# Will this change to a Trainium2 kernel pass its check?

The kernel runs 3 model parts in a row (nemotron, olmoe, olmo) on the 8 cores of one Trainium2 chip. It is written with Tile and Bass and kept as a source tree under src/, which a build step joins into one file. The check builds it, runs it in the instruction-level simulator with the race detector on, and compares the outputs with a reference. The source before the change passes.

## The change

~~~diff
--- a/src/nemotron/down.py
+++ b/src/nemotron/down.py
@@ -18,44 +18,50 @@
     if k % 2:
         return L.nc.scalar.activation(out=out, in_=ps, func=ACT.Copy, scale=scale)
     return times(L.nc, out, ps, scale)
-def products(L, banks, columns):
+def products(L, banks, columns, i):
+    for ps, column in zip(banks, columns):
+        L.nc.tensor.matmul(
+            ps[:], lhsT=L.hid[i][:, 0:NEXT_T], rhs=tile_of(L, i, column), start=i == 0, stop=i == FF_T - 1
+        )
+def products_below(L, banks, qs, i):
+    for ps, q in zip(banks, qs):
+        for h in range(2):
+            L.nc.tensor.matmul(
+                ps[64 * h : 64 * (h + 1), :], lhsT=L.hid[i][:, NEXT_T:T], rhs=tile_of(L, i, below_columns(h, q)),
+                start=i == 0, stop=i == FF_T - 1,
+            )
+def send_next(L):
+    tile, columns = L.sb.part.tile, range(0, NEXT_D, 512)
+    part = tile([NEXT_T, NEXT_D], BF16, "part_next")
+    L.part_below = tile([NEXT_T, 3, 512], BF16, "part_below")
+    L.part_right = tile([NEXT_T, 1024], BF16, "part_right")
+    banks, below = [L.ps("down") for _ in columns], [L.ps("down") for _ in range(2)]
     for i in range(FF_T):
-        for ps, column in zip(banks, columns):
-            L.nc.tensor.matmul(
-                ps[:], lhsT=L.hid[i][:, 0:NEXT_T], rhs=tile_of(L, i, column), start=i == 0, stop=i == FF_T - 1
-            )
-def products_below(L, banks, qs):
-    for i in range(FF_T):
-        for ps, q in zip(banks, qs):
-            for h in range(2):
-                L.nc.tensor.matmul(
-                    ps[64 * h : 64 * (h + 1), :], lhsT=L.hid[i][:, NEXT_T:T], rhs=tile_of(L, i, below_columns(h, q)),
-                    start=i == 0, stop=i == FF_T - 1,
-                )
-def send_next(L):
-    part, columns = L.sb.part.tile([NEXT_T, NEXT_D], BF16, "part_next"), range(0, NEXT_D, 512)
-    banks = [L.ps("down") for _ in columns]
-    products(L, banks, columns)
+        products(L, banks, columns, i)
+        if i < FF_T - 1:
+            products_below(L, below, (0, 1), i)
     for k, ps in enumerate(banks):
         move_out(L, k, by_columns(part)[:, k], ps[:], L.rstd_rows[:, 0:1])
     scatter_rows(L, L.parts[:], part[:])
     load_fourth(L, L.xchg.sent(L.parts))
-    L.part_below = L.sb.part.tile([NEXT_T, 3, 512], BF16, "part_below")
-    L.part_right = L.sb.part.tile([NEXT_T, 1024], BF16, "part_right")
-def below(L, qs):
-    banks = [L.ps("down") for _ in qs]
-    products_below(L, banks, qs)
-    for q, ps in zip(qs, banks):
+    products_below(L, below, (0, 1), FF_T - 1)
+    for q, ps in enumerate(below):
         move_out(L, q, L.part_below[:, q], ps[:], L.rstd_rows[:, 1:2])
-def right(L):
-    columns = (NEXT_D, NEXT_D + 512)
-    banks = [L.ps("down") for _ in columns]
-    products(L, banks, columns)
-    for k, ps in enumerate(banks):
-        move_out(L, k, by_columns(L.part_right)[:, k], ps[:], L.rstd_rows[:, 0:1])
-    scatter_rows(L, L.parts_right[:], L.part_right[:])
-def send_below(L):
-    below(L, (2,))
-    flat = lambda tile: tile[:].rearrange("p q c -> p (q c)")
-    L.xchg.scatter(flat(L.parts_below), flat(L.part_below), "R (h S a) f -> S (R h a) f", sizes={"h": 2})
+class Rest:
+    def __init__(self, L):
+        self.L, self.right, self.below = L, [L.ps("down") for _ in range(2)], [L.ps("down")]
+    def add_right(self, tiles):
+        for i in tiles:
+            products(self.L, self.right, (NEXT_D, NEXT_D + 512), i)
+    def add_below(self, tiles):
+        for i in tiles:
+            products_below(self.L, self.below, (2,), i)
+    def send(self):
+        L = self.L
+        for k, ps in enumerate(self.right):
+            move_out(L, k, by_columns(L.part_right)[:, k], ps[:], L.rstd_rows[:, 0:1])
+        scatter_rows(L, L.parts_right[:], L.part_right[:])
+        move_out(L, 1, L.part_below[:, 2], self.below[0][:], L.rstd_rows[:, 1:2])
+        flat = lambda tile: tile[:].rearrange("p q c -> p (q c)")
+        L.xchg.scatter(flat(L.parts_below), flat(L.part_below), "R (h S a) f -> S (R h a) f", sizes={"h": 2})
 
--- a/src/nemotron/plan.py
+++ b/src/nemotron/plan.py
@@ -26,6 +26,6 @@
     "kk": 7, "z": (5, 6, 4), "zv": 2, "kr": 2, "vp": 3, "gt": (1, 7, 3, 3),
     "s": (1, 0, 7), "pT": (1, 0, 7), "o": (5, 6, 3), "cb": 4,
     "gb2": 3, "x2": (3, 4, 6), "sums": 5, "x2_rows": (7, 0), "tot": 7,
-    "up": (0, 1, 2, 5, 6), "down": (3, 4, 7, 6, 0, 1, 2, 5, 7), "c_own": 4, "sum": (4, 7, 6, 0), "late_sum": (5, 6, 7),
+    "up": (0, 1, 2, 5, 6), "down": (3, 4, 7, 6, 0, 1, 6, 7, 0), "c_own": 2, "sum": (3, 4, 5, 2), "late_sum": (5, 6, 7),
 }
 
--- a/src/olmoe/attend.py
+++ b/src/olmoe/attend.py
@@ -9,11 +9,11 @@
 def make_room(L):
     L.st_every = L.sb.make.tile([N_CORES, 2 * T], F32, "st_every")
     return (L.st_every,)
-def attend(L):
+def start(L):
     load_rest(L)
     transpose_x(L)
     input_rms(L)
-    keep_warm(L, 3)
+def attend(L):
     L.ps_qk, L.ps_v = L.ps("qk", [T, 2, DC]), L.ps("v", [T, DC])
     L.st = L.sb.work.tile([T, 2], F32, "st")
     project(L, L.ps_qk[:, 0], "w_q")
--- a/src/schedule.py
+++ b/src/schedule.py
@@ -30,7 +30,6 @@
 from src.olmoe.overflow import overflow
 from src.olmoe.plan import BANKS as E_BANKS
 from src.olmoe.rows import TRANSFERS, make_room, rows, share
-WARM_X = 8
 WARM_X2 = 10
 def run(p):
     n = Layer(p, "nemotron", p.outs[0], N_BANKS, warm_cols=128)
@@ -61,16 +60,20 @@
     with n.xchg.block("sum", room, n_down.TRANSFERS + 1, own_sends=True):
         n_down.send_next(n)
         n_finish.own_centers(n, e.ownsel)
+        n_finish.open_next(n)
+        rest = n_down.Rest(n)
+        rest.add_right(range(3))
         enter("n.finish")
-        n_down.below(n, (0, 1))
-        n_finish.open_next(n)
         n_finish.sum_next(n, e.x, e.rowsel)
         e_loads.load_ahead(e)
         e_prepare.spread_input_gain(e)
-        n_down.right(n)
-        n_down.send_below(n)
-        keep_warm(e, WARM_X)
+        rest.add_right(range(3, 6))
+        rest.add_below(range(6))
         enter("e.attend")
+        e_attend.start(e)
+        rest.add_right(range(6, 9))
+        rest.add_below(range(6, 9))
+        rest.send()
         e_attend.attend(e)
 def olmoe(enter, n, e, o):
     n_finish.store_next(n, e.x)
~~~

## Review

The diff reassigns PSUM banks in the "down", "c_own" and "sum" entries of src/nemotron/plan.py and interleaves matmul accumulation in src/nemotron/down.py. This look at plan.py asks which banks every nemotron name uses.

~~~text
$ cat -n src/nemotron/plan.py | sed -n '1,40p'
1	from src.common.arena import LOW, MID, R1, R2, R3, SIDE, Span
2	from src.common.base import KIB
3	AREAS = {
4	    "w_up": Span(LOW, 54 * KIB, "n.start", "n.up"),
5	    "w_qkv": Span(SIDE, 30 * KIB, "n.start", "n.attend"),
6	    "w_o": Span(R3, 18 * KIB, "n.start", "n.project"),
7	    "w_down": Span(MID, 54 * KIB, "n.up", "n.down"),
8	    "x": Span(R2, 12 * KIB, "n.start", "n.attend"),
9	    "u": Span(LOW + 54 * KIB, 9984, "n.attend", "n.attend"),
10	    "work": Span(MID, 54 * KIB, "n.start", "n.project"),
11	    "mix_all": Span(MID + 54 * KIB, 9216, "n.attend", "n.project"),
12	    "x2_all": Span(LOW + 54 * KIB, 9216, "n.project", "n.up"),
13	    "norm2": Span(SIDE, 16 * KIB, "n.project", "n.up"),
14	    "tail": Span(SIDE + 24 * KIB, 8 * KIB, "n.project", "n.finish"),
15	    "part": Span(MID + 54 * KIB, 9216, "n.down", "n.finish"),
16	    "recv": Span(R3, 4096, "n.down", "n.finish"),
17	    "recv_late": Span(R2 + 6144, 5120, "n.down", "e.late"),
18	    "x2_rows": Span(R2, 6144, "n.project", "e.late"),
19	    "x_rows": Span(MID + 8 * KIB, 4096, "n.finish", "n.finish"),
20	    "late_rows": Span(R3 + 4096, 5120, "e.late", "e.finish"),
21	    "keep": Span(R1, 4096, "n.start", "e.late"),
22	}
23	BANKS = {
24	    "warm": 7, "warm_x": 6, "warm_mix": 2, "warm_x2": 6,
25	    "c_row": 6, "xT": (0, 1, 2, 3, 4, 5, 6), "b_a": 7, "tabs": 3, "rstd": 3, "rep": (0, 4),
26	    "kk": 7, "z": (5, 6, 4), "zv": 2, "kr": 2, "vp": 3, "gt": (1, 7, 3, 3),
27	    "s": (1, 0, 7), "pT": (1, 0, 7), "o": (5, 6, 3), "cb": 4,
28	    "gb2": 3, "x2": (3, 4, 6), "sums": 5, "x2_rows": (7, 0), "tot": 7,
29	    "up": (0, 1, 2, 5, 6), "down": (3, 4, 7, 6, 0, 1, 2, 5, 7), "c_own": 4, "sum": (4, 7, 6, 0), "late_sum": (5, 6, 7),
30	}
~~~

Lines 7, 15 and 19 of src/nemotron/plan.py give w_down a span ending at n.down, part one ending at n.finish, and x_rows a place inside MID; "down" now lists nine turns. Line 1 imports Span from src.common.arena. What does the end phase of a span do, and does it release tiles or wait for later readers?

~~~text
$ cat -n src/common/arena.py | sed -n '1,75p'
1	from collections import Counter
2	from contextlib import contextmanager
3	from itertools import combinations
4	from types import SimpleNamespace
5	from typing import NamedTuple
6	from src.common.base import BF16, F32, KIB, bytes_of
7	from src.common.stages import STAGES
8	SBUF_BYTES = 212832
9	BANK_BYTES = 2 * KIB
10	LOW = 0
11	MID = 64 * KIB
12	SIDE = 128 * KIB
13	R0 = 160 * KIB
14	R1 = R0 + 2560
15	R2 = R1 + 4096
16	R3 = R2 + 12288
17	R4 = R3 + 9216
18	R5 = R4 + 9216
19	R6 = R5 + 5632
20	class Span(NamedTuple):
21	    at: int
22	    size: int
23	    first: str
24	    last: str
25	    def holds(self, stage):
26	        return STAGES.index(self.first) <= STAGES.index(stage) <= STAGES.index(self.last)
27	    def meets(self, other):
28	        bytes_meet = self.at < other.at + other.size and other.at < self.at + self.size
29	        return bytes_meet and (self.holds(other.first) or other.holds(self.first))
30	class Area:
31	    def __init__(self, arena, name, span):
32	        self.arena, self.name, self.span, self.next = arena, name, span, 0
33	    def tile(self, shape, dtype, name, at=None):
34	        start = self.next if at is None else at
35	        end = start + bytes_of(shape, dtype)
36	        self.next = max(self.next, end)
37	        assert end <= self.span.size, f"{self.name}: {name} ends {end - self.span.size} bytes too late"
38	        assert self.span.holds(self.arena.now), f"{self.name} is not there in {self.arena.now}"
39	        return self.arena.sbuf.tile(shape, dtype, name=name, offset=self.span.at + start)
40	    def slots(self, n, shape, dtype, name):
41	        for turn in range(1 << 30):
42	            yield self.tile(shape, dtype, name, at=turn % n * bytes_of(shape, dtype))
43	class Banks:
44	    def __init__(self, arena, plan):
45	        self.arena, self.plan, self.turns = arena, plan, Counter()
46	        for name in plan:
47	            assert isinstance(plan[name], int) or self._ring(name), f"{name} has no banks"
48	    def _ring(self, name):
49	        while isinstance(self.plan[name], str):
50	            name = self.plan[name]
51	        return name
52	    def __call__(self, name, shape=None, dtype=F32):
53	        ring = self._ring(name)
54	        bank = self.plan[ring]
55	        if not isinstance(bank, int):
56	            bank = bank[self.turns[ring] % len(bank)]
57	            self.turns[ring] += 1
58	        shape = shape or [128, BANK_BYTES // (2 if dtype == BF16 else 4)]
59	        return self.arena.psum.tile(shape, dtype, name=f"ps_{name}", offset=BANK_BYTES * bank)
60	class Arena:
61	    def __init__(self, sbuf, psum, plans):
62	        self.sbuf, self.psum, self.plans, self.now = sbuf, psum, plans, STAGES[0]
63	        spans = {f"{layer}.{name}": span for layer, plan in plans.items() for name, span in plan.items()}
64	        for name, span in spans.items():
65	            assert span.at % 32 == 0 and span.at + span.size <= SBUF_BYTES, f"{name} is outside SBUF"
66	        for (a, one), (b, other) in combinations(spans.items(), 2):
67	            assert not one.meets(other), f"{a} and {b} share bytes in one stage"
68	    def enter(self, stage):
69	        assert STAGES.index(stage) >= STAGES.index(self.now), f"{stage} comes before {self.now}"
70	        self.now = stage
71	    def areas(self, layer):
72	        return SimpleNamespace(**{k: Area(self, f"{layer}.{k}", span) for k, span in self.plans[layer].items()})
73	@contextmanager
74	def open_arena(tc, plans):
75	    with tc.tile_pool(name="sbuf", bufs=1) as sbuf, tc.psum_pool(name="psum", bufs=1) as psum:
~~~

The diff gives the changed turns of line 29 of src/nemotron/plan.py, yet the order in which tiles are requested comes from the schedule. This look at the hunk of src/schedule.py asks in which order the phases are entered, and which calls lie before and after the rewritten block.

~~~text
$ cat -n src/schedule.py | sed -n '28,105p'
28	from src.olmoe.experts import expand as e_expand
29	from src.olmoe.experts import gather as e_gather
30	from src.olmoe.overflow import overflow
31	from src.olmoe.plan import BANKS as E_BANKS
32	from src.olmoe.rows import TRANSFERS, make_room, rows, share
33	WARM_X = 8
34	WARM_X2 = 10
35	def run(p):
36	    n = Layer(p, "nemotron", p.outs[0], N_BANKS, warm_cols=128)
37	    e = Layer(p, "olmoe", p.outs[1], E_BANKS)
38	    o = Layer(p, "olmo", p.outs[2], O_BANKS)
39	    nemotron(p.arena.enter, n, e)
40	    olmoe(p.arena.enter, n, e, o)
41	    olmo(p.arena.enter, n, e, o, p)
42	def nemotron(enter, n, e):
43	    enter("n.start")
44	    n_start(n)
45	    enter("n.attend")
46	    n_attend(n)
47	    enter("n.project")
48	    sent = n_project(n)
49	    enter("n.up")
50	    n_loads.load_third(n, [sent])
51	    n.c.fill_rest()
52	    e_prepare.load_small_inputs(e)
53	    e_prepare.make_constants(e)
54	    n_finish.make_selectors(n)
55	    n_expand(n)
56	    enter("n.down")
57	    e_prepare.finish_constants(e)
58	    n_finish.fill_selectors(n)
59	    e.x = e.sb.x.tile([NEXT_T, NEXT_D], BF16, "e_x")
60	    room = (*n_down.make_room(n), e.x, *e_attend.make_room(e))
61	    with n.xchg.block("sum", room, n_down.TRANSFERS + 1, own_sends=True):
62	        n_down.send_next(n)
63	        n_finish.own_centers(n, e.ownsel)
64	        enter("n.finish")
65	        n_down.below(n, (0, 1))
66	        n_finish.open_next(n)
67	        n_finish.sum_next(n, e.x, e.rowsel)
68	        e_loads.load_ahead(e)
69	        e_prepare.spread_input_gain(e)
70	        n_down.right(n)
71	        n_down.send_below(n)
72	        keep_warm(e, WARM_X)
73	        enter("e.attend")
74	        e_attend.attend(e)
75	def olmoe(enter, n, e, o):
76	    n_finish.store_next(n, e.x)
77	    enter("e.rows")
78	    with e.xchg.block("rows", make_room(e), TRANSFERS, own_sends=True):
79	        rows(e)
80	        enter("e.share")
81	        share(e)
82	        enter("e.late")
83	        e_loads.load_down_ahead(e)
84	        n_finish.sum_rest(n, e.rowsel)
85	        e.xchg.settle("rows")
86	    enter("e.overflow")
87	    overflow(e)
88	    keep_warm(e, WARM_X2)
89	    enter("e.gather")
90	    o.x_halves = o.sb.x_halves.tile([B, 2 * D], BF16, "x_halves")
91	    room = (*e_finish.make_room(e), o.x_halves, *n_finish.make_late_room(n), *o_qkv.make_sums_room(o))
92	    with e.xchg.block("hidden", room, e_finish.TRANSFERS + n_finish.TRANSFERS + 1, own_sends=True):
93	        e_gather(e)
94	        enter("e.expand")
95	        e_expand(e)
96	        o_prepare.load_small_inputs(o)
97	        o_prepare.make_constants(o)
98	        o_prepare.make_row_selectors(o)
99	        enter("e.down")
100	        o_loads.load_early_keys(o)
101	        last = e_down(e)
102	        enter("e.finish")
103	        o_loads.load_keys(o, [last])
104	        o_loads.load_values(o)
105	        e_finish.finish(e, o.x_halves)
~~~

The arena lines showed that spans are checked by assertions when the arena is made and when a tile is created, and that Banks returns a PSUM tile at the planned bank offset without a test for live neighbours; the schedule lines showed the old tiles made and drained before e.attend. Which banks do the olmoe names have, and which of them are requested in n.finish and e.attend while the new Rest tiles live?

~~~text
$ grep -rnE 'L\.ps\(|e\.ps\(|BANKS|keep_warm|\.ps\b.*=|NEXT_D =|NEXT_T =|FF_T =' src
src/nemotron/norm1.py:3:from src.common.pe import keep_warm, move_scaled, row_to_all, side_by_side
src/nemotron/norm1.py:8:    ps = L.ps("b_a")
src/nemotron/norm1.py:22:    row = L.ps("c_row")[TH : TH + 1]
src/nemotron/norm1.py:34:        ps = L.ps("xT")
src/nemotron/norm1.py:41:            keep_warm(L, 5, "warm_x")
src/nemotron/norm1.py:82:    rep = L.ps("rep")
src/nemotron/norm1.py:86:    L.rstd_ps = L.ps("rstd")
src/nemotron/norm1.py:97:    cb, row, ones = L.ps("cb"), L.idc[TH : TH + 1].rearrange("p a t -> p (a t)"), L.c.ones[TH : TH + 1]
src/nemotron/norm1.py:114:    tabs = L.ps("tabs")
src/nemotron/down.py:37:    banks = [L.ps("down") for _ in columns]
src/nemotron/down.py:46:    banks = [L.ps("down") for _ in qs]
src/nemotron/down.py:52:    banks = [L.ps("down") for _ in columns]
src/nemotron/config.py:9:FF_T = FF // N_CORES // 128
src/nemotron/config.py:19:NEXT_T, NEXT_D = 128, 2048
src/nemotron/start.py:5:from src.common.pe import keep_warm
src/nemotron/start.py:16:    keep_warm(L, 76)
src/nemotron/start.py:18:    keep_warm(L, 6)
src/nemotron/norm2.py:7:    ps = L.ps("gb2", dtype=BF16)
src/nemotron/norm2.py:22:    tot = L.ps("tot")
src/nemotron/project.py:2:from src.common.pe import accumulate, copy_by, keep_warm, side_by_side
src/nemotron/project.py:22:    L.x2_ps = [L.ps("x2") for _ in range(NO)]
src/nemotron/project.py:26:    keep_warm(L, 26)
src/nemotron/project.py:36:    sums = L.ps("sums")
src/nemotron/project.py:56:        ps = L.ps("x2_rows")[0:n, 0 : 128 * NO]
src/nemotron/plan.py:23:BANKS = {
src/nemotron/up.py:3:from src.common.pe import copy_by, keep_warm
src/nemotron/up.py:9:    keep_warm(L, 44, "warm_x2")
src/nemotron/up.py:17:    banks = [L.ps("up") for _ in range(5)]
src/nemotron/finish.py:25:    ps = L.ps("c_own", [SPREAD, 3])
src/nemotron/finish.py:38:    L.next_banks = [L.ps("sum", [SPREAD, 512]) for _ in range(4)]
src/nemotron/finish.py:57:        ps = L.ps("late_sum", [TR, 512])
src/nemotron/finish.py:62:        ps = L.ps("late_sum", [TR, 512])
src/nemotron/attend.py:2:from src.common.pe import keep_warm, side_by_side
src/nemotron/attend.py:48:        self.s = L.ps("s")[:, 0 : 3 * TH].rearrange("p (b k) -> p b k", b=3)
src/nemotron/attend.py:77:        pt = L.ps("pT")
src/nemotron/attend.py:83:        o = L.ps("o")
src/nemotron/attend.py:144:    keep_warm(L, 4, "warm_mix")
src/nemotron/attend.py:147:    keep_warm(L, 4, "warm_mix")
src/nemotron/attend.py:150:    keep_warm(L, 4, "warm_mix")
src/nemotron/attend.py:153:    keep_warm(L, 4, "warm_mix")
(118 lines in all)
~~~

Line 31 of src/schedule.py imports the olmoe banks from src/olmoe/plan.py, and the Rest tiles would now live across olmoe code in n.finish and e.attend. Which banks do transpose, gain spread, input rms and the projections of olmoe take, and where do its SBUF areas lie against the w_down span?

~~~text
$ cat -n src/olmoe/plan.py | sed -n '1,55p'
1	from src.common.arena import LOW, MID, R1, R2, R3, R4, R5, R6, SIDE, Span
2	from src.common.base import KIB
3	AREAS = {
4	    "w_qkv": Span(SIDE, 24 * KIB, "n.down", "e.attend"),
5	    "w_o": Span(SIDE + 24 * KIB, 8 * KIB, "e.attend", "e.rows"),
6	    "half_0": Span(LOW, 64 * KIB, "n.down", "e.gather"),
7	    "gate_1": Span(MID, 32 * KIB, "e.rows", "e.expand"),
8	    "up_1": Span(MID + 32 * KIB, 32 * KIB, "e.share", "e.expand"),
9	    "w_down_ahead": Span(SIDE, 8 * KIB, "e.late", "e.down"),
10	    "w_down": Span(LOW, 56 * KIB, "e.expand", "e.down"),
11	    "x": Span(R4, 4096, "n.down", "e.share"),
12	    "x_work": Span(MID, 8 * KIB, "e.attend", "e.attend"),
13	    "work": Span(MID + 32 * KIB, 20 * KIB, "e.attend", "e.rows"),
14	    "part": Span(SIDE + 10 * KIB, 4096, "e.rows", "e.rows"),
15	    "x2_rows": Span(SIDE + 14 * KIB, 4096, "e.share", "e.share"),
16	    "x2": Span(R3, 4096, "e.attend", "e.gather"),
17	    "parts": Span(R3 + 4096, 4096, "e.attend", "e.share"),
18	    "hid_all": Span(SIDE + 8 * KIB, 4 * KIB, "e.gather", "e.down"),
19	    "full": Span(SIDE + 12 * KIB, 8 * KIB, "e.gather", "o.start"),
20	    "junk": Span(R4, 4096, "e.gather", "e.gather"),
21	    "late": Span(R2, 11 * KIB, "e.gather", "e.finish"),
22	    "y": Span(R2 + 11 * KIB, 1024, "e.down", "o.start"),
23	    "last": Span(SIDE + 20 * KIB, 2 * KIB, "e.down", "e.down"),
24	    "out": Span(R1, 4096, "e.finish", "o.start"),
25	    "over_weights": Span(SIDE + 8 * KIB, 24 * KIB, "e.overflow", "e.overflow"),
26	    "over": Span(R2, 12 * KIB, "e.overflow", "e.overflow"),
27	    "rows": Span(R4 + 4096, 5120, "n.up", "e.rows"),
28	    "make": Span(R6, 5984, "n.up", "e.share"),
29	    "const": Span(R5, 5632, "n.up", "e.finish"),
30	}
31	ATTENTION = ("ga", "xT", "g", "r", "st", "qkT", "s", "rn", "pT", "m")
32	ROWS = ("part", "gates", "gm", "slot", "put", "count", "x2")
33	EXPERTS = ("scales", "hidT", "last_rows", "by_token", "dn")
34	BANKS = {
35	    "warm": 7,
36	    "qk": 5, "v": 6, "turns": (0, 1, 2, 3, 4), **dict.fromkeys(ATTENTION + ROWS, "turns"),
37	    "over": (0, 1, 2, 3, 4), "over_out": 5,
38	    "gather": (1, 2, 3, 4), "gate": 0, "up": 5, "last": (6, 1),
39	    "tail": (2, 3, 4, 0, 1), **dict.fromkeys(EXPERTS, "tail"), "y": (5, 6),
40	}
~~~

The diff splits attend of src/olmoe/attend.py into start and attend, and in the diff src/schedule.py calls start while Rest still accumulates. What do transpose_x and input_rms allocate and write, and what do they read?

~~~text
$ cat -n src/olmoe/attend.py | sed -n '1,70p'
1	from src.common.base import ACT, ALU, BF16, F32, N_CORES, bcast_lead
2	from src.common.norms import inverse_rms, inverse_sqrt, share_sums, square_sum, times, totals_along, totals_down
3	from src.common.pe import (
4	    accumulate, by_dve, in_banks, keep_warm, row_to_all, spread_rows, times_gain, transposed,
5	)
6	from src.common.softmax import exp_rows, normalize_rows
7	from src.olmoe.config import D, DC, HD, HL, KT, NEG, SCORE_SCALE, T
8	from src.olmoe.loads import load_rest
9	def make_room(L):
10	    L.st_every = L.sb.make.tile([N_CORES, 2 * T], F32, "st_every")
11	    return (L.st_every,)
12	def attend(L):
13	    load_rest(L)
14	    transpose_x(L)
15	    input_rms(L)
16	    keep_warm(L, 3)
17	    L.ps_qk, L.ps_v = L.ps("qk", [T, 2, DC]), L.ps("v", [T, DC])
18	    L.st = L.sb.work.tile([T, 2], F32, "st")
19	    project(L, L.ps_qk[:, 0], "w_q")
20	    row_sum(L, 0)
21	    project(L, L.ps_qk[:, 1], "w_k")
22	    row_sum(L, 1)
23	    rotation_tables(L)
24	    send_row_sums(L)
25	    rotate(L)
26	    project(L, L.ps_v[:], "w_v")
27	    value_rows(L)
28	    raw_scores(L)
29	    keep_warm(L, 8)
30	    norm_factors(L)
31	    keep_warm(L, 8)
32	    mix(L)
33	def transpose_x(L):
34	    L.xT = L.sb.x_work.tile([128, KT, T], BF16, "xT")
35	    columns = transposed(L, [L.x[:, k::KT] for k in range(KT)])
36	    in_banks(L, "xT", L.xT[:], 4, columns, BF16, times_gain(L, L.ga, 4))
37	def input_rms(L):
38	    L.rstd = L.sb.const.tile([T, 1], F32, "e_rstd")
39	    inverse_rms(L.nc, L.rstd[:], L.x[:], L.sb.x_work.tile([T, D], BF16, "sq_junk")[:], L.eps)
40	def project(L, out, name):
41	    accumulate(L.nc, out, zip((L.xT[:, i] for i in range(KT)), L.w[name]))
42	def rotation_tables(L):
43	    nc, work = L.nc, L.sb.work
44	    ps_g = L.ps("g", [T, 2 * DC])
45	    row_to_all(nc, ps_g[:], L.gqk_row[:].rearrange("o i c -> o (i c)"), L.c.ones[0:1])
46	    ps_r = L.ps("r", [T, 2, HD // 2])
47	    for i, name in enumerate(("cos", "sin")):
48	        spread_rows(nc, ps_r[:, i], L.rows[name][:].rearrange("a (j f) -> a j f", j=8), L.spread)
49	    cs = work.tile([T, 2, HD // 2], F32, "cs")
50	    nc.vector.tensor_copy(out=cs[:], in_=ps_r[:])
51	    shape = [T, 4 * HL, HD // 2]
52	    L.gc, L.gs = (work.tile(shape, F32, name) for name in ("gc", "gs"))
53	    g = ps_g[:].rearrange("p (n e) -> p n e", n=4 * HL)
54	    for out, i in ((L.gc, 0), (L.gs, 1)):
55	        nc.vector.tensor_tensor(out=out[:], in0=g, in1=bcast_lead(cs[:, i], 4 * HL), op=ALU.mult)
56	def row_sum(L, i):
57	    junk = L.sb.work.tile([T, DC], F32, f"st_junk{i}")
58	    square_sum(L.nc, L.st[:, i : i + 1], L.ps_qk[:, i], junk[:], scale=L.rstd[:])
59	def send_row_sums(L):
60	    ps = L.ps("st", [1, 2, T])
61	    for i in range(2):
62	        L.nc.tensor.matmul(ps[:, i], lhsT=L.st[:, i : i + 1], rhs=L.c.ident_f[:], start=True, stop=True)
63	    share_sums(L, L.st_every, ps[:].rearrange("o i t -> o (i t)"), L.sb.make, L.nc.scalar.copy)
64	def rotate(L):
65	    nc, work = L.nc, L.sb.work
66	    src = L.ps_qk[:].rearrange("p i c -> p (i c)")
67	    a, b = (work.tile([T, 2 * HL, 2, HD // 2], F32, f"rot_{n}") for n in "ab")
68	    for out, t in ((a, L.gc), (b, L.gs)):
69	        nc.vector.scalar_tensor_tensor(
70	            out=out[:].rearrange("p i w e -> p (i w e)"), in0=src, scalar=L.rstd[:],
~~~

Olmoe lines 36 and 35 give ga and xT the ring over banks 0 to 4, and warm bank 7; w_o lies on the bytes of the nemotron tail, x_work on the start of w_down. Open hazards: bank 0 shared by ga and Rest, tail or w_down overwritten. Which tiles are in tail, x_rows, hid and w_down, and where is ga requested?

~~~text
$ grep -rnE 'sb\.tail|sb\.x_rows|rstd_rows|L\.hid\b|hid =|sb\.w_down|def tile_of|"ga"|spread_input_gain|def below_columns|sb\.keep|sb\.w_o|turns\[|L\.ps = ' src
src/nemotron/norm1.py:96:    L.c_tok = L.sb.keep.tile([128, 2], BF16, "c_tok")
src/nemotron/down.py:12:def below_columns(h, q):
src/nemotron/down.py:14:def tile_of(L, i, column):
src/nemotron/down.py:25:                ps[:], lhsT=L.hid[i][:, 0:NEXT_T], rhs=tile_of(L, i, column), start=i == 0, stop=i == FF_T - 1
src/nemotron/down.py:32:                    ps[64 * h : 64 * (h + 1), :], lhsT=L.hid[i][:, NEXT_T:T], rhs=tile_of(L, i, below_columns(h, q)),
src/nemotron/down.py:40:        move_out(L, k, by_columns(part)[:, k], ps[:], L.rstd_rows[:, 0:1])
src/nemotron/down.py:49:        move_out(L, q, L.part_below[:, q], ps[:], L.rstd_rows[:, 1:2])
src/nemotron/down.py:55:        move_out(L, k, by_columns(L.part_right)[:, k], ps[:], L.rstd_rows[:, 0:1])
src/nemotron/start.py:28:    nc, work, keep = L.nc, L.sb.work, L.sb.keep
src/nemotron/start.py:50:    L.pick = L.sb.keep.tile([128, FF_T], F32, "pick")
src/nemotron/start.py:52:    L.odd_even = L.sb.keep.tile([2 * N_CORES, 2], BF16, "odd_even")
src/nemotron/norm2.py:12:    L.g2 = L.sb.keep.tile([128, NO, N_CORES], F32, "g2")
src/nemotron/norm2.py:32:    m, v, log, std = (L.sb.keep.tile([TH, 2], F32, f"n2_{k}") for k in ("m", "v", "log", "std"))
src/nemotron/norm2.py:38:    m, v, log, L.rstd_rows = (L.sb.keep.tile([128, 2], F32, f"n2_rows_{k}") for k in ("m", "v", "log", "rstd"))
src/nemotron/norm2.py:40:    powers(L.nc, v[:], log[:], ((L.rstd_rows[:], -1.0),))
src/nemotron/project.py:14:    L.part = L.sb.keep.tile([2 * N_CORES, 2, T], BF16, "part")
src/nemotron/project.py:58:        mine = L.sb.tail.tile([n, 128 * NO], BF16, f"x2_rows_mine{k}")
src/nemotron/up.py:18:    L.hid = [L.sb.tail.tile([128, T], BF16, f"hid{f}") for f in range(FF_T)]
src/nemotron/up.py:48:        squared_relu(nc, L.hid[f][:], out, relu[:])
src/nemotron/finish.py:12:    nc, keep = L.nc, L.sb.keep.tile
src/nemotron/finish.py:30:    L.c_own = L.sb.keep.tile([SPREAD, 3], F32, "c_own")
src/nemotron/finish.py:41:    rows = L.sb.x_rows.tile([SPREAD, NEXT_D], BF16, "x_rows")
src/nemotron/loads.py:34:    loads, L.w["w_o"] = zip(*(cut(L.sb.w_o, f"wo{h}", wo[h], [N_CORES]) for h in range(HEADS)))
src/nemotron/loads.py:48:    loads, L.w["w_down", g] = cut(L.sb.w_down, f"wd{g}", wd[:, :, columns], tiles)
src/nemotron/qkv.py:44:    gr = (L.sb.keep if name == "up" else L.sb.work).tile([128, 128], BF16, f"gr_{name}")
src/schedule.py:69:        e_prepare.spread_input_gain(e)
src/common/arena.py:56:            bank = bank[self.turns[ring] % len(bank)]
src/common/arena.py:57:            self.turns[ring] += 1
src/olmoe/experts.py:66:    hid = tile([128, F], BF16, "e_hid")
src/olmoe/overflow.py:30:    act, hid = tile([T, F], F32, "over_act"), tile([T, F], BF16, "over_hid")
src/olmoe/plan.py:31:ATTENTION = ("ga", "xT", "g", "r", "st", "qkT", "s", "rn", "pT", "m")
src/olmoe/prepare.py:42:def spread_input_gain(L):
src/olmoe/prepare.py:43:    ps = L.ps("ga", [128, KT])
src/olmoe/prepare.py:45:    L.ga = L.sb.const.tile([128, KT], F32, "ga")
src/olmoe/loads.py:11:    loads, L.w["w_o"] = cut(L.sb.w_o, "wo", L.ins["w_o"].rearrange("(h p) c -> p h c", h=HL), [HL])
src/olmoe/loads.py:33:    L.stream.load("e_down_ahead", down_loads(L, L.sb.w_down_ahead, range(AHEAD)))
src/olmoe/loads.py:35:    L.stream.load("e_down", down_loads(L, L.sb.w_down, range(AHEAD, XT)))
src/olmo/mlp.py:11:    L.hid = [tile([B, HC], BF16, f"o_hid{k}") for k in range(2)]
src/olmo/mlp.py:39:    gated(L.nc, L.hid[half][:], ps[64 : 64 + B, :], sg)
src/olmo/mlp.py:41:    blocks = [L.hid[half][:, f:HC:FH] for f in range(FH)]
(43 lines in all)
~~~

The earlier listing stopped at 40 of 118 lines and printed none of the olmoe lines, so the turns that the olmoe ring has spent before xT are not shown. Which olmoe and common lines request PSUM tiles, so that the bank of ga and of each xT group can be counted?

~~~text
$ grep -rnE 'L\.ps\(|in_banks\(L|^KT|^    for .*banks|ps\(name' src/olmoe
src/olmoe/down.py:7:    ps_y = [L.ps("y", [T, HALF]) for _ in range(2)]
src/olmoe/down.py:14:        ps = L.ps("dn", [128, DT])
src/olmoe/down.py:24:    ps = L.ps("dn", [128, DT])
src/olmoe/down.py:40:    ps = L.ps("last_rows", [128, 4, 128], BF16)
src/olmoe/down.py:47:    ps = L.ps("by_token", [128, 4, T])
src/olmoe/experts.py:13:    L.ps_g, L.ps_u = (L.ps(name, [128, F]) for name in ("gate", "up"))
src/olmoe/experts.py:14:    L.ps_last = [L.ps("last", [128, F // 2]) for _ in range(2)]
src/olmoe/experts.py:29:    banks, move = [L.ps("gather", [128, 4, 128]) for _ in range(4)], times_gain(L, L.gm, 4)
src/olmoe/experts.py:75:    in_banks(L, "hidT", L.hidT[:], 2, transposed(L, [hid[:, k::4] for k in range(4)]), BF16)
src/olmoe/routing.py:7:    ps = L.ps("gates", [T, X])
src/olmoe/routing.py:18:    ps = L.ps("slot", [T, n])
src/olmoe/routing.py:35:    in_banks(L, "put", L.put[:], TEAM, transposed(L, blocks), BF16, by_dve(L))
src/olmoe/routing.py:40:    ps = L.ps("count", [1, 8 * X])
src/olmoe/routing.py:53:    ps = L.ps("scales", [128, XC + 1])
src/olmoe/config.py:14:KT = D // 128
src/olmoe/overflow.py:20:    in_banks(L, "over", hT[:], 4, columns, F32, times_gain(L, L.gm, 4))
src/olmoe/overflow.py:33:    ps_o = L.ps("over_out", [T, DT])
src/olmoe/overflow.py:37:            ps = L.ps("over", [T, F])
src/olmoe/overflow.py:45:        in_banks(L, "over", hidT[:], 4, transposed(L, [hid[:, i::4] for i in range(4)]), BF16, by_dve(L))
src/olmoe/rows.py:25:    banks = [L.ps("x2", [SPREAD, 512]) for _ in range(4)]
src/olmoe/rows.py:34:    in_banks(L, "part", by_columns(part), 1, columns)
src/olmoe/rows.py:39:    for n, ps in enumerate(banks):
src/olmoe/prepare.py:43:    ps = L.ps("ga", [128, KT])
src/olmoe/prepare.py:48:    ps = L.ps("gm", [128, 2, 8])
src/olmoe/attend.py:17:    L.ps_qk, L.ps_v = L.ps("qk", [T, 2, DC]), L.ps("v", [T, DC])
src/olmoe/attend.py:36:    in_banks(L, "xT", L.xT[:], 4, columns, BF16, times_gain(L, L.ga, 4))
src/olmoe/attend.py:44:    ps_g = L.ps("g", [T, 2 * DC])
src/olmoe/attend.py:46:    ps_r = L.ps("r", [T, 2, HD // 2])
src/olmoe/attend.py:60:    ps = L.ps("st", [1, 2, T])
src/olmoe/attend.py:84:    in_banks(L, "qkT", qkT[:], 2 * HL, transposed(L, blocks), BF16, by_dve(L))
src/olmoe/attend.py:85:    L.ps_s = L.ps("s", [T, HL, T])
src/olmoe/attend.py:89:    ps = L.ps("rn", [T, T + 1])
src/olmoe/attend.py:114:    in_banks(L, "pT", pT[:], HL, transposed(L, [p[:, h] for h in range(HL)]), BF16, by_dve(L))
src/olmoe/attend.py:115:    ps_m = L.ps("m", [HD, HL, T])
~~~

Line 18 of src/nemotron/up.py puts hid in tail, norm2.py line 38 puts rstd_rows in keep, so hid meets w_o while rstd_rows does not meet it; prepare.py line 43 requests ga inside spread_input_gain. Does ga write its bank 0 there, who reads it, and has gm taken a turn of the ring earlier?

~~~text
$ cat -n src/olmoe/prepare.py | sed -n '1,60p'
1	from src.common.base import ALU, BF16, F32, bcast_lead
2	from src.common.constants import clear, fill_causal, fill_residues, match, select
3	from src.common.pe import spread_rows
4	from src.common.stream import Load
5	from src.common.token_rows import STEP, TR
6	from src.olmoe.config import CAP, DC, EPS, KT, NEG
7	def load_small_inputs(L):
8	    ins, tile, loads, L.rows = L.ins, L.sb.rows.tile, [], {}
9	    def rows16(name, shape, src):
10	        L.rows[name] = tile([16, *shape], BF16, f"rows_{name}")
11	        loads.append(Load(L.rows[name], src))
12	    rows16("g_a", [128], ins["g_a"].rearrange("(a f) -> a f", a=16))
13	    for name in ("cos", "sin", "gates"):
14	        rows16(name, [8 * ins[name].shape[1]], ins[name].rearrange("(a j) f -> a (j f)", a=16))
15	    rows16("g_m", [2, 64], ins["g_m"].rearrange("(c a f) -> a c f", c=2, a=16))
16	    L.gqk_row = tile([1, 2, DC], BF16, "gqk_row")
17	    loads += [Load(L.gqk_row, ins[g][:].unsqueeze(0), L.gqk_row[:, i]) for i, g in enumerate(("g_qn", "g_kn"))]
18	    L.stream.small("e", loads)
19	def make_constants(L):
20	    nc, const, ones = L.nc, L.sb.const.tile, L.c.ones_f
21	    L.spread = L.sb.make.tile([16, 8, 128], BF16, "spread")
22	    match(nc, L.spread[:], bcast_lead(ones[0:16], 8), [[-1, 8], [1, 128]], -8)
23	    L.eps = const([128, 1], F32, "e_eps")
24	    nc.gpsimd.memset(L.eps[:], EPS)
25	    L.half_ident = const([128, 128], BF16, "half_ident")
26	    nc.gpsimd.tensor_scalar(out=L.half_ident[:], in0=L.c.ident[:], scalar1=0.5, scalar2=None, op0=ALU.mult)
27	    L.before = const([128, 128], BF16, "before")
28	    select(nc, L.before[:], ones[:], [[1, 128]], ALU.is_gt, -1)
29	    L.iota = const([128, CAP], F32, "iota")
30	    nc.gpsimd.iota(
31	        L.iota[:], pattern=[[1, CAP]], base=0, channel_multiplier=0, allow_small_or_imprecise_dtypes=True
32	    )
33	    L.causal = const([128, 128], F32, "causal")
34	    fill_causal(nc, L.causal, [[-1, 128]], NEG)
35	    L.rowsel = const([128, TR, STEP], BF16, "rowsel")
36	    L.ownsel = const([128, TR, STEP], BF16, "ownsel")
37	    clear(nc, L.rowsel, L.ownsel)
38	def finish_constants(L):
39	    nc = L.nc
40	    nc.scalar.copy(out=L.ownsel[:, :, 0:1], in_=L.own.part(L.c.ident, TR).unsqueeze(2))
41	    fill_residues(nc, L.rowsel[:, :, 0], L.c.ident)
42	def spread_input_gain(L):
43	    ps = L.ps("ga", [128, KT])
44	    spread_rows(L.nc, ps[:], L.rows["g_a"][:].rearrange("a (j f) -> a j f", j=8), L.spread)
45	    L.ga = L.sb.const.tile([128, KT], F32, "ga")
46	    L.nc.vector.tensor_copy(out=L.ga[:], in_=ps[:])
47	def spread_expert_gain(L):
48	    ps = L.ps("gm", [128, 2, 8])
49	    for c in range(2):
50	        spread_rows(L.nc, ps[:, c], L.rows["g_m"][:, c].rearrange("a (j f) -> a j f", j=8), L.spread)
51	    L.gm = L.sb.const.tile([128, KT], F32, "gm")
52	    L.nc.vector.tensor_copy(out=L.gm[:], in_=ps[:].rearrange("p c j -> p (c j)"))
~~~

Tile creation at an offset comes from arena.psum.tile and arena.sbuf.tile, so the library decides what happens when a new tile meets the bytes of a live one. Which docs lines describe how a tile is released, overlapped offsets, and the wait of a new tile?

~~~text
$ grep -rnE '[Rr]elease|overlap|last (use|access|read)|deadlock' docs
(library or docs, not printed)
~~~

Lines 43 to 46 of src/olmoe/prepare.py show that ga is written by spread_rows and copied out at once by nc.vector; gm, requested at line 48, stands in another function whose call is not shown. The docs search pointed to lines 36 to 71 of 02-tile.md. Does a wait follow the order of creation or of first writes?

~~~text
$ cat -n docs/trainium-docs/programming-models/02-tile.md | sed -n '40,72p'
(library or docs, not printed)
~~~

The Tile page, lines 46 to 64, says of tiles placed with offset= that a tile's first write waits for the last use of tiles written earlier on its bytes, so first writes decide, not creation; ga thus precedes Rest.below on bank 0. The diff runs products_below before load_fourth: which w_down columns does src/nemotron/loads.py line 48 place where, and does load_fourth load some?

~~~text
$ cat -n src/nemotron/loads.py | sed -n '1,75p'
1	from src.common.base import BF16, F32, N_CORES
2	from src.common.stream import Load, cut
3	from src.nemotron.config import D, FF_T, HEADS, KT, NEXT_D, ROT, T, TH, TQ, XB, XC
4	def by_partition(w):
5	    return w.rearrange("(b p c) f -> p b c f", b=XB, p=128)
6	def load_inputs(L, make_identities, ones_under):
7	    nc, ins, work = L.nc, L.ins, L.sb.work
8	    L.g1 = work.tile([128, KT], BF16, "g1")
9	    g_a = ins["g_a"][:].rearrange("(b p c) -> p b c", b=XB, p=128)
10	    L.stream.small("n_gain", [Load(L.g1, g_a, L.g1[:].rearrange("p (b c) -> p b c", b=XB))])
11	    L.x = [L.sb.x.tile([TH + 1, 2, D // XB], BF16, f"x{b}") for b in range(XB)]
12	    L.b_row = work.tile([128, D // XB], BF16, "b_row")
13	    nc.vector.memset(L.b_row[:].bitcast(F32), 0.0)
14	    make_identities(L)
15	    ones = [ones_under(L, 0, nc.vector), ones_under(L, 1, nc.gpsimd)]
16	    x = ins["x"].rearrange("(a p) (b f) -> b p a f", p=TH, b=XB)
17	    for b in range(XB):
18	        L.stream.single(Load(L.x[b], x[b], L.x[b][0:TH]), ones)
19	    L.trig = work.tile([2 * TQ, T // TQ, ROT], BF16, "trig")
20	    loads = [Load(L.b_row, ins["b_a"][:].rearrange("(b f) -> b f", b=XB), L.b_row[0:XB])]
21	    for i, name in enumerate(("cos", "sin")):
22	        loads.append(Load(L.trig, ins[name].rearrange("(q s) f -> q s f", q=TQ), L.trig[i * TQ : (i + 1) * TQ]))
23	    L.stream.small("n_vectors", loads)
24	def k_q_v(L):
25	    loads = []
26	    for name, n in (("w_k", XC), ("w_q", 4), ("w_v", XC)):
27	        for b in range(XB):
28	            some, slices = cut(L.sb.w_qkv, f"{name}{b}", by_partition(L.ins[name])[:, b], [n] * (XC // n))
29	            loads += some
30	            L.w.setdefault(name, []).extend(slices)
31	    return loads
32	def out_proj(L):
33	    wo = L.ins["w_o"].rearrange("(r h p) f -> h p r f", r=N_CORES, h=HEADS)
34	    loads, L.w["w_o"] = zip(*(cut(L.sb.w_o, f"wo{h}", wo[h], [N_CORES]) for h in range(HEADS)))
35	    return sum(loads, [])
36	def norm2_gains(L):
37	    names = ("g_m", "b_m")
38	    L.gb2_rows = [L.sb.work.tile([KT, 128], BF16, f"{name}_rows") for name in names]
39	    return [Load(t, L.ins[name][:].rearrange("(k p) -> k p", p=128)) for t, name in zip(L.gb2_rows, names)]
40	def up_proj(L, n, lo, hi):
41	    wu = L.ins["w_up"].rearrange("(r n p) f -> n p r f", r=N_CORES, n=3)
42	    loads, slices = cut(L.sb.w_up, f"wu{n}_{lo}", wu[n][:, lo:hi], [hi - lo])
43	    L.w["w_up"] |= {(n, r): one for r, one in zip(range(lo, hi), slices)}
44	    return loads
45	def down_proj(L, g):
46	    wd = L.ins["w_down"].rearrange("(i p) f -> p i f", p=128)
47	    columns, tiles = (slice(NEXT_D, D), [3, 3, 3]) if g else (slice(0, NEXT_D), [3, 3, 2, 1])
48	    loads, L.w["w_down", g] = cut(L.sb.w_down, f"wd{g}", wd[:, :, columns], tiles)
49	    return loads
50	def load_first(L):
51	    L.w = {"w_up": {}}
52	    L.stream.load("n_first", k_q_v(L) + out_proj(L) + up_proj(L, 0, 0, 2) + up_proj(L, 0, 2, 4))
53	    L.stream.load("n_gains", norm2_gains(L))
54	def load_second(L):
55	    L.stream.load("n_second", up_proj(L, 0, 4, 6) + up_proj(L, 0, 6, 7), L.xchg.sent(L.mix_all[1].tile))
56	def load_third(L, behind):
57	    cuts = [(0, 7, 8)] + [(n, r, r + 2) for n in (1, 2) for r in range(0, N_CORES, 2)]
58	    loads = sum([up_proj(L, *one) for one in cuts] + [down_proj(L, g) for g in range(2)], [])
59	    L.stream.load("n_third", loads[:-2], behind)
60	    L.last_loads = loads[-2:]
61	def load_fourth(L, behind):
62	    L.stream.load("n_fourth", L.last_loads[:1], behind)
63	def load_fifth(L, behind):
64	    L.stream.load("n_fifth", L.last_loads[1:], behind)
~~~

The last lines answer both questions: wd0 holds columns 0 to 2047 and wd1 the rest, each cut by rows of FF, and load_fourth loads the second of the three wd1 parts, load_fifth the third. The bodies of below_columns, load_rest, in_banks and sum_next were not printed, so the points resting on them stay likely. Does the changed kernel pass?

## Verdict

1. The change interleaves PE accumulation and keeps two right banks and one below bank open into e.attend.
2. Banks: "down" has nine turns; send_next takes 3, 4, 7, 6, 0, 1 and Rest takes 6, 7, 0. keep_warm on olmoe bank 7 leaves that interval at WARM_X and attend.py line 16. qk, v and the later keep_warm follow rest.send.
3. Ring of olmoe: schedule.py lines 42 to 74 and prepare.py show ga as the first turn, bank 0; load_rest, unread, likely takes none. xT then takes four banks for 16 columns in fours, 1 to 4, likely without touching 6, 7 or 0.
4. ga is written and copied before Rest first writes bank 0. By the Tile page first writes, not creation, decide the wait, so no cycle arises.
5. SBUF: hid lies in tail, and w_o covers it. The w_o load now precedes the last hid readers, but its first write waits for their last use; PE likely needs nothing behind that load. rstd_rows lies in keep until e.late.
6. x_work lies in the first part of wd0; right reads wd1. The old split suggests that below (0, 1) reads wd0 and below (2) wd1; below_columns was not read.
7. This weighs most: a read in send_next of the wd1 part that load_fourth loads, ahead of load_fourth, would be a bad read. It remains open, judged likely harmless. load_fifth's caller is also unread, though the order of scatters is unchanged.

Forecast: passes.

## The check

~~~text
tile_stack_nemotron_olmoe_olmo_b.py: 51 modules, 2784 lines
Relative error of output 0 in the simulator: 6.171e-03
Relative error of output 1 in the simulator: 7.142e-03
Relative error of output 2 in the simulator: 8.822e-03
1 passed
~~~

## What the pass rests on

The changed kernel passed with three outputs compared, which does not show why. The trace rests on xT taking banks 1 to 4 while Rest accumulates on banks 6, 7 and 0, with in_banks of src/common/pe.py, imported at lines 3 to 5 of src/olmoe/attend.py, unread. Where do in_banks and transposed stand in that file, and which lines write the bank?

~~~text
$ grep -rnE 'def |L\.ps\(|matmul|transpose\(' src/common/pe.py
2:def accumulate(nc, out, pairs, start=True, stop=True, each=None, **how):
5:        last = nc.tensor.matmul(
11:def side_by_side(nc, out, width, pairs, start=True, stop=True):
13:        nc.tensor.matmul(
17:def copy_by(nc, k):
19:def in_banks(L, name, out, size, fill, dtype=F32, move=None):
23:        ps = L.ps(name, list(part.shape), dtype)
32:def transposed(L, blocks, ident=None):
34:    return lambda ps, i: L.nc.tensor.transpose(ps, blocks[i], ident)
35:def move_scaled(nc, k, out, ps, gain):
41:def times_gain(L, gain, size):
43:def by_dve(L):
45:def row_to_all(nc, ps, row, ones):
46:    nc.tensor.matmul(ps, lhsT=ones, rhs=row, start=True, stop=True)
47:def spread_rows(nc, ps, rows, spread):
49:def keep_warm(L, n, bank="warm", behind=None, each=lambda inst: inst):
53:    ps = L.ps(bank)
56:        each(nc.tensor.matmul(ps[:, :8], lhsT=zeros[:k, :128], rhs=behind, start=True, stop=True))
58:        last = nc.tensor.matmul(ps[:, 0:cols], lhsT=zeros[:, 0:128], rhs=zeros[:, 0:cols], start=True, stop=True)
~~~

The list puts in_banks at lines 19 to 31 of src/common/pe.py with one bank request at line 23, and line 34 writes it by a tensor transpose; no request stands inside transposed. Does in_banks request one bank for each group of four and move each group out at once, so that xT spends four turns?

~~~text
$ cat -n src/common/pe.py | sed -n '17,48p'
17	def copy_by(nc, k):
18	    return nc.scalar.copy if k % 2 else nc.vector.tensor_copy
19	def in_banks(L, name, out, size, fill, dtype=F32, move=None):
20	    n = out.shape[1]
21	    for k, at in enumerate(range(0, n, size)):
22	        part = out[:, at : min(at + size, n)]
23	        ps = L.ps(name, list(part.shape), dtype)
24	        for i in range(part.shape[1]):
25	            fill(ps[:, i], at + i)
26	        if move:
27	            last = move(k, part, ps[:])
28	        else:
29	            last = copy_by(L.nc, k)(out=part, in_=ps[:])
30	        first = last if at == 0 else first
31	    return first
32	def transposed(L, blocks, ident=None):
33	    ident = L.c.ident[:] if ident is None else ident
34	    return lambda ps, i: L.nc.tensor.transpose(ps, blocks[i], ident)
35	def move_scaled(nc, k, out, ps, gain):
36	    if k % 2 == 0:
37	        return nc.vector.tensor_tensor(out=out, in0=ps, in1=bcast_mid(gain, out.shape[2]), op=ALU.mult)
38	    for j in range(out.shape[1]):
39	        last = nc.scalar.activation(out=out[:, j], in_=ps[:, j], func=ACT.Copy, scale=gain[:, j : j + 1])
40	    return last
41	def times_gain(L, gain, size):
42	    return lambda k, out, ps: move_scaled(L.nc, 0, out, ps, gain[:, size * k : size * (k + 1)])
43	def by_dve(L):
44	    return lambda _, out, ps: L.nc.vector.tensor_copy(out, ps)
45	def row_to_all(nc, ps, row, ones):
46	    nc.tensor.matmul(ps, lhsT=ones, rhs=row, start=True, stop=True)
47	def spread_rows(nc, ps, rows, spread):
48	    accumulate(nc, ps, ((spread[:, j], rows[:, j]) for j in range(8)))
~~~

The list of pe.py leaves unread the body of load_rest, imported at line 8 of src/olmoe/attend.py, which runs between ga and xT. Do the load functions ahead of load_rest request a PSUM tile, so that the ring over banks 0 to 4 would shift by a turn?

~~~text
$ cat -n src/olmoe/loads.py | sed -n '1,36p'
1	from src.common.stream import cut, rows_of
2	from src.olmoe.config import HL, KT, XC, XT
3	AHEAD = 2
4	def qkv_loads(L, names):
5	    loads = []
6	    for n in names:
7	        some, L.w[n] = cut(L.sb.w_qkv, n, rows_of(L.ins[n], KT), [KT])
8	        loads += some
9	    return loads
10	def out_loads(L):
11	    loads, L.w["w_o"] = cut(L.sb.w_o, "wo", L.ins["w_o"].rearrange("(h p) c -> p h c", h=HL), [HL])
12	    return loads
13	def half_loads(L, c, name):
14	    area = {(1, "w_gate"): L.sb.gate_1, (1, "w_up"): L.sb.up_1}.get((c, name), L.sb.half_0)
15	    loads = []
16	    for e in range(XC):
17	        half = L.ins[name][e].rearrange("(c p j) f -> c p j f", c=2, j=8)[c]
18	        some, L.w[name, e, c] = cut(area, f"{name}{e}_{c}", half, [8])
19	        loads += some
20	    return loads
21	def down_loads(L, area, experts):
22	    loads = []
23	    for x in experts:
24	        some, rows = cut(area, f"wd{x}", rows_of(L.ins["w_down"][x], 4), [4] if x < XT - 1 else [2, 2])
25	        loads += some
26	        L.w["w_down"].append(rows)
27	    return loads
28	def load_ahead(L):
29	    L.w = {}
30	    L.stream.load("e_ahead", qkv_loads(L, ("w_q", "w_k", "w_v")) + half_loads(L, 0, "w_gate"))
31	def load_down_ahead(L):
32	    L.w["w_down"] = []
33	    L.stream.load("e_down_ahead", down_loads(L, L.sb.w_down_ahead, range(AHEAD)))
34	def load_down(L):
35	    L.stream.load("e_down", down_loads(L, L.sb.w_down, range(AHEAD, XT)))
36	def load_rest(L):
~~~

The diff leaves lines 1 to 17 of src/nemotron/down.py unprinted, and the trace left below_columns open. This look asks which weight tile tile_of and below_columns pick for q of 0, 1 and 2, and whether the current file holds the order of Rest as in the diff.

~~~text
$ cat -n src/nemotron/down.py | sed -n '1,67p'
1	from src.common.base import ACT, BF16
2	from src.common.norms import times
3	from src.common.token_rows import by_columns, scatter_rows
4	from src.nemotron.config import FF_T, NEXT_D, NEXT_T, T
5	from src.nemotron.loads import load_fourth
6	TRANSFERS = 4
7	def make_room(L):
8	    L.parts = L.sb.recv.tile([NEXT_T, NEXT_D], BF16, "n_parts")
9	    L.parts_right = L.sb.recv_late.tile([NEXT_T, 1024], BF16, "parts_right")
10	    L.parts_below = L.sb.recv_late.tile([NEXT_T, 3, 512], BF16, "parts_below")
11	    return L.parts, L.parts_right, L.parts_below
12	def below_columns(h, q):
13	    return 1024 * h + 512 * q if q < 2 else NEXT_D + 512 * h
14	def tile_of(L, i, column):
15	    w, at = (L.w["w_down", 0], column) if column < NEXT_D else (L.w["w_down", 1], column - NEXT_D)
16	    return w[i][:, at : at + 512]
17	def move_out(L, k, out, ps, scale):
18	    if k % 2:
19	        return L.nc.scalar.activation(out=out, in_=ps, func=ACT.Copy, scale=scale)
20	    return times(L.nc, out, ps, scale)
21	def products(L, banks, columns, i):
22	    for ps, column in zip(banks, columns):
23	        L.nc.tensor.matmul(
24	            ps[:], lhsT=L.hid[i][:, 0:NEXT_T], rhs=tile_of(L, i, column), start=i == 0, stop=i == FF_T - 1
25	        )
26	def products_below(L, banks, qs, i):
27	    for ps, q in zip(banks, qs):
28	        for h in range(2):
29	            L.nc.tensor.matmul(
30	                ps[64 * h : 64 * (h + 1), :], lhsT=L.hid[i][:, NEXT_T:T], rhs=tile_of(L, i, below_columns(h, q)),
31	                start=i == 0, stop=i == FF_T - 1,
32	            )
33	def send_next(L):
34	    tile, columns = L.sb.part.tile, range(0, NEXT_D, 512)
35	    part = tile([NEXT_T, NEXT_D], BF16, "part_next")
36	    L.part_below = tile([NEXT_T, 3, 512], BF16, "part_below")
37	    L.part_right = tile([NEXT_T, 1024], BF16, "part_right")
38	    banks, below = [L.ps("down") for _ in columns], [L.ps("down") for _ in range(2)]
39	    for i in range(FF_T):
40	        products(L, banks, columns, i)
41	        if i < FF_T - 1:
42	            products_below(L, below, (0, 1), i)
43	    for k, ps in enumerate(banks):
44	        move_out(L, k, by_columns(part)[:, k], ps[:], L.rstd_rows[:, 0:1])
45	    scatter_rows(L, L.parts[:], part[:])
46	    load_fourth(L, L.xchg.sent(L.parts))
47	    products_below(L, below, (0, 1), FF_T - 1)
48	    for q, ps in enumerate(below):
49	        move_out(L, q, L.part_below[:, q], ps[:], L.rstd_rows[:, 1:2])
50	class Rest:
51	    def __init__(self, L):
52	        self.L, self.right, self.below = L, [L.ps("down") for _ in range(2)], [L.ps("down")]
53	    def add_right(self, tiles):
54	        for i in tiles:
55	            products(self.L, self.right, (NEXT_D, NEXT_D + 512), i)
56	    def add_below(self, tiles):
57	        for i in tiles:
58	            products_below(self.L, self.below, (2,), i)
59	    def send(self):
60	        L = self.L
61	        for k, ps in enumerate(self.right):
62	            move_out(L, k, by_columns(L.part_right)[:, k], ps[:], L.rstd_rows[:, 0:1])
63	        scatter_rows(L, L.parts_right[:], L.part_right[:])
64	        move_out(L, 1, L.part_below[:, 2], self.below[0][:], L.rstd_rows[:, 1:2])
65	        flat = lambda tile: tile[:].rearrange("p q c -> p (q c)")
66	        L.xchg.scatter(flat(L.parts_below), flat(L.part_below), "R (h S a) f -> S (R h a) f", sizes={"h": 2})
~~~

Line 13 of src/nemotron/down.py puts below tiles 0 and 1 in wd0, tile 2 in wd1; in_banks spends one turn per group, so four groups would take banks 1 to 4. The body of load_rest, from line 36 of src/olmoe/loads.py, was not reached. May Tile reorder the PE instructions, or does src/ fix the order by manual_schedule?

~~~text
$ grep -rnE 'manual_schedule|TileContext\(|priority|schedule=|reuse_waits|in_order|\.block\(' src
src/main.py:16:    with open_program(tc, plans) as arena, tc.manual_schedule(engines=engines):
src/nemotron/project.py:16:    with L.xchg.block("x2", (first.tile, last.tile, L.part, L.x2_rows), 5):
src/nemotron/attend.py:29:    with L.xchg.block("mix", (first.tile, last.tile), 2):
src/schedule.py:60:    with n.xchg.block("sum", room, n_down.TRANSFERS + 1, own_sends=True):
src/schedule.py:81:    with e.xchg.block("rows", make_room(e), TRANSFERS, own_sends=True):
src/schedule.py:95:    with e.xchg.block("hidden", room, e_finish.TRANSFERS + n_finish.TRANSFERS + 1, own_sends=True):
src/schedule.py:116:    with o.xchg.block("olmo", o_qkv.make_room(o), o_finish.TRANSFERS, own_sends=True):
src/olmoe/overflow.py:46:        with L.xchg.block("over", [every], 1):
~~~

The search shows manual_schedule at line 16 of src/main.py, with engines given, so each listed engine likely keeps source order. Reading in_banks and down.py lines 50 to 66 together shows that bank 0 keeps the open below sum out of the way of xT. Does the kernel fail once that sum stands on bank 1?

The ninth turn of "down", bank 0, keeps the open Rest.below sum off the banks of the xT transposes. On bank 1 the first xT group would first write a bank on which Rest.below was written earlier, so it must wait for the last use, the move_out in Rest.send. That move_out needs the matmuls for FF tiles 6 to 8, which follow the transposes in source order on nc.tensor. Under manual_schedule the transposes and the later matmuls then wait on each other, and the build should refuse the kernel with a deadlock.

~~~diff
--- a/src/nemotron/plan.py
+++ b/src/nemotron/plan.py
@@ -26,6 +26,6 @@
     "kk": 7, "z": (5, 6, 4), "zv": 2, "kr": 2, "vp": 3, "gt": (1, 7, 3, 3),
     "s": (1, 0, 7), "pT": (1, 0, 7), "o": (5, 6, 3), "cb": 4,
     "gb2": 3, "x2": (3, 4, 6), "sums": 5, "x2_rows": (7, 0), "tot": 7,
-    "up": (0, 1, 2, 5, 6), "down": (3, 4, 7, 6, 0, 1, 6, 7, 0), "c_own": 2, "sum": (3, 4, 5, 2), "late_sum": (5, 6, 7),
+    "up": (0, 1, 2, 5, 6), "down": (3, 4, 7, 6, 0, 1, 6, 7, 1), "c_own": 2, "sum": (3, 4, 5, 2), "late_sum": (5, 6, 7),
 }
 
~~~

Likely a deadlock at the build: Tile's scheduler should report it, likely naming the wait for a tile slot of ps_xT on bank 1 behind ps_down, before any core runs.

~~~text
tile_stack_nemotron_olmoe_olmo_b.py: 51 modules, 2784 lines
E   concourse.bass_interp.DeadlockException: Deadlock detected!
E   Tile ps_xT_1859 (needed by I-1860, InstMatmult from src/common/pe.py:34) is waiting for a slot of tag 'offset=2048 bytes=2048 bufs=1 align_bytes=32' of pool 'psum' (bufs=1); all of that tag's slots are held by ps_down_1767.
E   Tile wo_0_1841 (needed by I-5907, InstRemoteWaitInc from src/common/stream.py:31) is waiting for a slot of tag 'offset=155648 bytes=8192 bufs=1 align_bytes=32' of pool 'sbuf' (bufs=1); live tiles on the bytes of that tag's free slots: hid6_1306, hid7_1307, hid8_1308.
E   If the tiles on a line above must be live at the same time, raise bufs= for their tag or give some of them another tag.
E   If tiles on the same bytes must be live at the same time, give one of them other bytes, for example with offset= or a larger ring window.
Core 0 deadlocked waiting for tile slot ps_xT_1859 (space=PSUM, bytes=262144, tag=Some("offset=2048 bytes=2048 bufs=1 align_bytes=32_psum_98")) in I-1860
Core 0 deadlocked waiting for tile slot wo_0_1841 (space=SB, bytes=1048576, tag=Some("offset=155648 bytes=8192 bufs=1 align_bytes=32_sbuf_95")) in I-5907
(cores stuck: [0]; every core's waits and its program are in check.log)
1 failed
~~~

## Why

In src/nemotron/plan.py the ninth turn of "down" puts the Rest.below sum on bank 0. That sum stays open across the xT transposes: src/schedule.py calls e_attend.start before the matmuls for FF tiles 6 to 8 and before rest.send moves the sum out. With that turn set to bank 1, the build stopped with a deadlock: ps_xT waited for the slot at offset 2048, held by ps_down. The same message shows wo_0 waiting for the bytes of hid6, hid7 and hid8; no run isolates that wait or the new banks of "c_own" and "sum". The versions that passed had no xT group on a down sum's bank between that sum's first matmul and its move_out in source order; the version that failed had one.

Read before the verdict: src/nemotron/plan.py:1-40, src/common/arena.py:1-75, src/schedule.py:28-105, src/olmoe/plan.py:1-55, src/olmoe/attend.py:1-70, src/olmoe/prepare.py:1-60, docs/trainium-docs/programming-models/02-tile.md:40-72, src/nemotron/loads.py:1-75.
